# Will this change to a Trainium2 kernel pass its check?

The kernel runs 3 model parts in a row (unet, mamba780, pythia1b) on the 8 cores of one Trainium2 chip. It is written with Tile and Bass and kept as a source tree under src/, which a build step joins into one file. The check builds it, runs it in the instruction-level simulator with the race detector on, and compares the outputs with a reference. The source before the change passes.

## The change

~~~diff
--- a/src/mamba/output.py
+++ b/src/mamba/output.py
@@ -33,7 +33,7 @@
     mm.then_inc(k.sem("mo.pe24"), 1)
     a.wait_ge(k.sem("mo.pe24"), 1)
     a.copy(s["p24"][:], bank[0:96, :]).then_inc(k.sem("mo.p24"), 1)
-    here, sent = k.sem("mg.r24"), k.sem("mo.l")
+    here, sent = k.sem("mg.r24"), k.sem("mg.l")
     p.wait_ge(k.sem("mg.sq"), 1)
     to_all(k, s["ssg24"][:].unsqueeze(2), s["ssq"][128 - LAST : 128, 2:3], "R p i -> S p R i", here, sent)
     p.wait_ge(k.sem("mo.p24"), 1)
--- a/src/mamba/prep.py
+++ b/src/mamba/prep.py
@@ -1,6 +1,6 @@
 from src.common.consts import pick_table, second_table
-from src.common.kernel import ALU, BF
-from src.common.stream import RING, TURN, ring
+from src.common.kernel import ACT, ALU, BF
+from src.common.stream import loaded
 from src.common.turn import columns as turned, turn
 from src.mamba.config import FOLD, MASK
 from src.mamba.plan import L_BC, L_BCX, L_U, L_UX, L_Z, L_ZX, vectors
@@ -53,20 +53,33 @@
     for m in range(3):
         mm = v.tensor_scalar(s["dskip"][:, m], s["eye_bf"][:], s["skc"][:, m : m + 1], None, ALU.mult)
     mm.then_inc(k.sem("mp.dv"), 1)
+def scaled(k, eng, name, chunks):
+    w, done = k.sb[name], k.sem("mp.w" if eng is k.dve else "mp.wa")
+    for ch in chunks:
+        col = k.sb["gcol"][:, ch : ch + 1]
+        if eng is k.dve:
+            eng.tensor_scalar(w[:, ch], w[:, ch], col, None, ALU.mult).then_inc(done, 1)
+        else:
+            eng.activation(w[:, ch], w[:, ch], ACT.Identity, scale=col).then_inc(done, 1)
+def repeated(k, name):
+    w = k.sb[name]
+    for ch, x, rows in FOLD:
+        k.dve.scalar_tensor_tensor(w[0:rows, ch], w[0:rows, x], k.sb["gcol"][0:rows, x : x + 1], w[0:rows, ch], ALU.mult, ALU.add).then_inc(k.sem("mp.w"), 1)
 def gains(k):
-    s, v = k.sb, k.dve
+    for eng, loads in ((k.dve, (L_U, L_UX, L_BC, L_BCX)), (k.act, (L_Z, L_ZX))):
+        for i in loads:
+            eng.wait_ge(*loaded(k, i))
+    k.act.wait_ge(k.sem("mp.dv"), 3)
+    scaled(k, k.dve, "wub", range(10))
+    scaled(k, k.act, "wz", range(10))
+    k.dve.wait_ge(k.sem("mp.w"), 10)
+    repeated(k, "wub")
+def late_gains(k):
+    v, w = k.dve, k.sb["wdt"][:, 0:10]
     v.wait_ge(k.sem("w.dt"), 16 * 6)
-    for i in (L_Z, L_ZX, L_U, L_UX, L_BC, L_BCX):
-        v.wait_ge(ring(k, i), TURN * (i // RING + 1))
-    done = k.sem("mp.w")
-    for n, name in enumerate(("wub", "wz", "wdt")):
-        w = s[name]
-        if name == "wdt":
-            v.tensor_tensor(w[:, 0:10], w[:, 0:10], s["gcol"][:, 0:10].unsqueeze(2).to_broadcast([128, 10, 6]), ALU.mult).then_inc(done, 1)
-        else:
-            for ch in range(10):
-                v.tensor_scalar(w[:, ch], w[:, ch], s["gcol"][:, ch : ch + 1], None, ALU.mult).then_inc(done, 1)
-        v.wait_ge(done, 14 * n + (1 if name == "wdt" else 10))
-        for ch, x, rows in FOLD:
-            v.scalar_tensor_tensor(w[0:rows, ch], w[0:rows, x], s["gcol"][0:rows, x : x + 1], w[0:rows, ch], ALU.mult, ALU.add).then_inc(done, 1)
+    v.tensor_tensor(w, w, k.sb["gcol"][:, 0:10].unsqueeze(2).to_broadcast([128, 10, 6]), ALU.mult).then_inc(k.sem("mp.w"), 1)
+    v.wait_ge(k.sem("mp.w"), 15)
+    repeated(k, "wdt")
+    v.wait_ge(k.sem("mp.wa"), 10)
+    repeated(k, "wz")
 
--- a/src/mamba/proj.py
+++ b/src/mamba/proj.py
@@ -9,7 +9,7 @@
 def dt(k, bank):
     y, w = k.sb["yT"], k.sb["wdt"]
     k.pe.wait_ge(k.sem("un.y"), 4)
-    k.pe.wait_ge(k.sem("mp.w"), 33)
+    k.pe.wait_ge(k.sem("mp.w"), 23)
     for i in range(3):
         whole(k, bank[:, 6 * i : 6 * i + 6], lambda ch: y[:, ch, 128 * i : 128 * i + 128], lambda ch: w[:, ch], k.sem("mj.pe"))
 def channels(k, bank, at):
--- a/src/mamba/rows.py
+++ b/src/mamba/rows.py
@@ -1,4 +1,4 @@
-from src.common.exchange import deal, to_rank0
+from src.common.exchange import GAIN, deal, on_rank0_wait, to_rank0
 from src.common.kernel import ALU, AXIS
 from src.common.roots import by_pool
 from src.mamba.config import CH, EPS, INNER, ROWS
@@ -74,4 +74,7 @@
     for dst, src in moves(0):
         k.act.dma_start(out=dst, in_=src).then_inc(k.sem(f"mo.own{j}"), 16)
     to_rank0(k, moves, f"mo.rows{j}")
+def stored(k, j):
+    k.pool.wait_ge(k.sem(f"mo.own{j}"), 48)
+    on_rank0_wait(k, f"mo.rows{j}", GAIN, f"y1.{j}")
 
--- a/src/schedule.py
+++ b/src/schedule.py
@@ -56,6 +56,7 @@
     k.pe.wait_ge(k.sem("un.h"), 8)
     warm(k, 14, k.ps[5])
     output.project(k)
+    prep.late_gains(k)
     p_prep.columns(k, k.ps[5])
     p_prep.keys(k, (k.ps[0], k.ps[1]), k.ps[7])
 def mamba_stream(k, y0):
@@ -145,14 +146,16 @@
     load_table(k, SQRT)
     rows.partial_pe(k, 4, b[3], (k.sem("mg.out"), 3))
     rows.copy(k, 4, b[3])
-def pythia_layer(k):
+def pythia_layer(k, y1):
     b = k.ps
     k.sp.wait_ge(k.sem("mo.xp"), 1)
     k.sp.wait_ge(k.sem("mg.r24"), 64)
     stream.issue(k, pythia.L_PO, pythia.out(k) + pythia.down(k, 1))
     m_output.sum24(k, b[6])
+    rows.partial_send(k, 0)
     rows.partial_pe(k, 5, b[1], (k.sem("mg.t"), 3))
     rows.copy(k, 5, b[1])
+    rows.partial_send(k, 1)
     p_norm.mean(k, b[6][:, 312:336])
     rows.partial_pe(k, 6, b[2], (k.sem("mg.t"), 4))
     rows.copy(k, 6, b[2])
@@ -169,14 +172,13 @@
         p_qkv.project(k, i, out)
     rows.copy(k, 7, b[7])
     rows.copy(k, 8, b[5])
+    rows.partial_send(k, 2)
+    on_rank0_wait(k, "un.rows", GAIN, "y0.ok")
     k.pe.wait_ge(*rows.copied(k, 3))
     p_qkv.finish(k, b[4][:, 0:96], b[6][:, 0:48], b[0])
     k.pe.wait_ge(*rows.copied(k, 5))
     p_attention.scores(k, b[3], b[1])
     p_attention.softmax(k, b[1])
-    k.pool.wait_ge(*stream.loaded(k, pythia.L_DN1))
-    for j in range(3):
-        rows.partial_send(k, j)
     ffn.up(k, b[0], range(0, 4))
     k.pe.wait_ge(k.sem("pq.dv"), 3)
     p_attention.turn(k, b[3], b[4])
@@ -184,27 +186,24 @@
     ffn.up(k, b[0], range(4, 8))
     load_table(k, GELU)
     ffn.gelu(k, b[0])
+    for j, bank in ((0, b[2]), (1, b[7])):
+        rows.finish(k, j, bank, rows.copied(k, 8))
+        rows.send(k, y1[j], j)
     p_output.partial(k, b[1])
     p_output.send(k, b[1])
-    on_rank0_wait(k, "un.rows", GAIN, "y0.ok")
 def last_rows(k, y1):
     b = k.ps
-    rows.finish(k, 0, b[2], rows.copied(k, 8))
-    rows.send(k, y1[0], 0)
-    rows.finish(k, 1, b[5])
-    rows.send(k, y1[1], 1)
-    rows.finish(k, 2, b[7])
+    rows.finish(k, 2, b[5])
+    rows.send(k, y1[2], 2)
     p_output.reduce_dve(k)
-    rows.send(k, y1[2], 2)
+    rows.stored(k, 0)
+    rows.stored(k, 1)
     p_output.rows(k, b[0])
-    for j in range(3):
-        k.pool.wait_ge(k.sem(f"mo.own{j}"), 48)
-        on_rank0_wait(k, f"mo.rows{j}", GAIN, f"y1.{j}")
+    rows.stored(k, 2)
     k.pool.wait_ge(k.sem("po.y"), 16)
     for n in range(5):
         k.pool.wait_ge(k.sem(f"agl{n}"), PIECES)
-    k.pool.wait_ge(k.sem("mg.l"), 16 * 6)
-    k.pool.wait_ge(k.sem("mo.l"), 64)
+    k.pool.wait_ge(k.sem("mg.l"), 16 * 10)
     k.pool.wait_ge(k.sem("mr.l"), 16 * 3)
     sends_done(k, 4)
 def store(k, out, dram):
@@ -222,7 +221,7 @@
     with arena.section(k, "mamba", [("y0.ok", [y0]), *((f"y1.{j}", [y1[j]]) for j in range(3))]):
         mamba_stream(k, y0)
         mamba_layer(k, y0)
-        pythia_layer(k)
+        pythia_layer(k, y1)
         last_rows(k, y1)
         k.sp.wait_ge(*stream.loaded(k, pythia.L_DN1))
     with k.tc.manual_schedule(engines={mybir.EngineType.SP}):
~~~

## Review

The change moves sends, splits the gain scaling over two engines and merges the semaphore mo.l into mg.l. What order do the stages have in src/schedule.py before the change?

~~~text
$ cat -n src/schedule.py | sed -n '1,80p'
1	from concourse import mybir
2	from src.common import arena, stream
3	from src.common.exchange import GAIN, PIECES, arrival, on_rank0_wait, sends_done
4	from src.common.kernel import BF
5	from src.common.warm import warm
6	from src.common.tables import EXP, GELU, SILU, SQRT, load_table
7	from src.mamba import conv as m_conv, decay, gate, norm, output as m_output, plan as mamba, prep, proj, rows, ssd
8	from src.pythia import attention as p_attention, ffn, norm as p_norm, output as p_output, plan as pythia, prep as p_prep, qkv as p_qkv
9	from src.unet import attention, conv, load, output, plan as unet
10	from src.unet.config import TAPS
11	def after_sends(k, n, *engs):
12	    for eng in engs:
13	        eng.wait_ge(k.sem(f"agl{n}"), PIECES)
14	def after_gather(k, n, *engs):
15	    for eng in engs:
16	        eng.wait_ge(arrival(k, n, "B"), 16 * (n // 2 + 1))
17	def unet_layer(k):
18	    load.dmas(k)
19	    stream.issue(k, unet.L_C1, unet.taps(k, 1, TAPS[:2]))
20	    q, key = unet.query_key(k, "q"), unet.query_key(k, "k")
21	    load.turn(k)
22	    prep.columns_begin(k)
23	    rows.squares_begin(k)
24	    prep.masks(k)
25	    conv.block1(k)
26	    load.late_dmas(k)
27	    after_gather(k, 0, k.act)
28	    stream.issue_by(k.act, k.sem("w.mo"), mamba.output_loads(k))
29	    prep.dmas(k)
30	    warm(k, 27, k.ps[7])
31	    conv.convolve1(k)
32	    after_gather(k, 0, k.sp)
33	    stream.issue(k, unet.L_C2, unet.taps(k, 2, TAPS) + q[:1])
34	    conv.block2(k)
35	    after_sends(k, 1, k.sp, k.act)
36	    stream.issue(k, unet.L_K, key[:1] + q[1:] + key[1:])
37	    stream.issue_by(k.act, k.sem("w.v"), unet.value(k))
38	    stream.issue_by(k.act, k.sem("w.o"), unet.out(k))
39	    warm(k, 25, k.ps[0])
40	    conv.convolve2(k)
41	    after_sends(k, 1, k.pool)
42	    stream.issue_by(k.pool, k.sem("w.qkv"), pythia.attention(k, "q"))
43	    conv.block3(k)
44	    after_gather(k, 2, k.sp)
45	    stream.issue(k, mamba.L_U, mamba.loads(k))
46	    stream.issue(k, pythia.L_KP, pythia.early(k))
47	    after_gather(k, 2, k.pool)
48	    stream.issue_by(k.pool, k.sem("w.dt"), mamba.dt_loads(k))
49	    stream.issue_by(k.pool, k.sem("w.qkv"), pythia.attention(k, "v"))
50	    prep.columns(k, k.ps[7])
51	    prep.diagonals(k)
52	    warm(k, 24, k.ps[5])
53	    attention.run(k, p_prep.dmas)
54	    conv.send(k, 3, "gB")
55	    prep.gains(k)
56	    k.pe.wait_ge(k.sem("un.h"), 8)
57	    warm(k, 14, k.ps[5])
58	    output.project(k)
59	    p_prep.columns(k, k.ps[5])
60	    p_prep.keys(k, (k.ps[0], k.ps[1]), k.ps[7])
61	def mamba_stream(k, y0):
62	    after_gather(k, 4, k.sp)
63	    stream.issue(k, pythia.L_VP, pythia.values(k) + pythia.up(k, 0) + pythia.up(k, 1))
64	    output.own_rows(k, y0)
65	    k.sp.wait_ge(k.sem("mj.pe"), 8)
66	    stream.issue(k, pythia.L_DN0, pythia.down(k, 0))
67	def mamba_layer(k, y0):
68	    b = k.ps
69	    k.pe.wait_ge(k.sem("pk.ac"), 6)
70	    output.turn_rows(k)
71	    norm.squares(k)
72	    proj.first(k, (b[3], b[1], b[2]))
73	    proj.dt(k, b[0])
74	    norm.sums(k, b[7])
75	    proj.channels(k, b[4], 128)
76	    decay.steps(k, b[0])
77	    proj.channels(k, b[5], 256)
78	    decay.cumulate(k, b[0])
79	    decay.fades(k, 0, b[7])
80	    norm.spread(k, b[6])
~~~

The same file holds the later stages that the change reorders. What stands on each engine around the moved sends in the second half of src/schedule.py?

~~~text
$ cat -n src/schedule.py | sed -n '81,160p'
81	    m_conv.pad(k)
82	    decay.fades(k, 1, b[0])
83	    for x in (2, 0, 1, 3, 4):
84	        m_conv.scale(k, x)
85	    decay.fades(k, 2, b[7])
86	    m_conv.taps(k, 0)
87	    decay.fades(k, 3, b[0])
88	    m_conv.taps(k, 1)
89	    decay.fades(k, 4, b[7])
90	    proj.gate(k, b[6], 2, "mn.dv", 2)
91	    gate.copy_z(k, 2, b[6])
92	    k.pool.wait_ge(k.sem("mj.pe"), 6)
93	    rows.residual(k)
94	    output.send_rows(k, y0)
95	    stream.issue_by(k.pool, k.sem("w.qkv"), pythia.attention(k, "k"))
96	    rows.repeat(k)
97	    for x in (2, 3, 4):
98	        m_conv.taps(k, x)
99	    load_table(k, SILU)
100	    for x in range(5):
101	        m_conv.activate(k, x)
102	    ssd.link(k, b[7])
103	    proj.gate(k, b[6], 1, "mg.z", 1)
104	    gate.copy_z(k, 1, b[6])
105	    ssd.turn(k)
106	    ssd.values(k)
107	    k.pe.wait_ge(k.sem("mf.ac"), 16)
108	    proj.gate(k, b[6], 0, "mg.z", 2)
109	    gate.copy_z(k, 0, b[6])
110	    gate.silu(k, 2)
111	    k.pe.wait_ge(k.sem("mf.ac"), 18)
112	    ssd.states(k, b[7], b[0])
113	    for c in (1, 0):
114	        gate.silu(k, c)
115	    ssd.inside(k, 2, b[4])
116	    rows.spread(k, 0, b[1])
117	    rows.spread(k, 1, b[2])
118	    ssd.carried(k, 2, b[7])
119	    gate.gate(k, 2, b[4])
120	    ssd.inside(k, 1, b[5])
121	    ssd.carried_pe(k, 1, b[0])
122	    ssd.inside(k, 0, b[3])
123	    rows.spread(k, 2, b[1], (k.sem("mr.rx"), 1))
124	    gate.turn(k, 2, b[6])
125	    ssd.carried_dve(k, 1, b[0])
126	    m_output.partial24(k, b[7])
127	    k.pe.wait_ge(k.sem("mg.t"), 2)
128	    k.pe.wait_ge(k.sem("ms.dv"), 13)
129	    m_output.residual_rows(k, b[4], b[6])
130	    gate.gate(k, 1, b[5])
131	    rows.partial_pe(k, 0, b[7], (k.sem("mo.p24"), 1))
132	    rows.partial_pe(k, 1, b[5], (k.sem("mg.dv"), 2))
133	    p_prep.gains(k)
134	    rows.copy(k, 0, b[7])
135	    rows.copy(k, 1, b[5])
136	    m_output.residual_turn(k, b[0])
137	    gate.turn(k, 1, b[1])
138	    gate.gate(k, 0, b[3])
139	    rows.partial_pe(k, 2, b[4], (k.sem("mo.x"), 3))
140	    gate.turn(k, 0, b[2])
141	    rows.copy(k, 2, b[4])
142	    rows.squares_send(k)
143	    rows.partial_pe(k, 3, b[0], (k.sem("mo.x"), 4))
144	    rows.copy(k, 3, b[0])
145	    load_table(k, SQRT)
146	    rows.partial_pe(k, 4, b[3], (k.sem("mg.out"), 3))
147	    rows.copy(k, 4, b[3])
148	def pythia_layer(k):
149	    b = k.ps
150	    k.sp.wait_ge(k.sem("mo.xp"), 1)
151	    k.sp.wait_ge(k.sem("mg.r24"), 64)
152	    stream.issue(k, pythia.L_PO, pythia.out(k) + pythia.down(k, 1))
153	    m_output.sum24(k, b[6])
154	    rows.partial_pe(k, 5, b[1], (k.sem("mg.t"), 3))
155	    rows.copy(k, 5, b[1])
156	    p_norm.mean(k, b[6][:, 312:336])
157	    rows.partial_pe(k, 6, b[2], (k.sem("mg.t"), 4))
158	    rows.copy(k, 6, b[2])
159	    rows.squares_scale(k)
160	    p_norm.variance(k, b[6][:, 336:360])
~~~

The remaining part holds the end of pythia_layer, last_rows and the sections. In which order do they run before the change?

~~~text
$ cat -n src/schedule.py | sed -n '161,240p'
161	    load_table(k, EXP)
162	    rows.partial_pe(k, 7, b[7], rows.copied(k, 0))
163	    rows.partial_pe(k, 8, b[5], rows.copied(k, 1))
164	    p_norm.affine(k, 0, "ha")
165	    p_norm.affine(k, 1, "hm")
166	    p_output.begin(k)
167	    k.pe.wait_ge(*rows.copied(k, 2))
168	    for i, out in enumerate((b[4][:, 0:48], b[4][:, 48:96], b[6][:, 0:48])):
169	        p_qkv.project(k, i, out)
170	    rows.copy(k, 7, b[7])
171	    rows.copy(k, 8, b[5])
172	    k.pe.wait_ge(*rows.copied(k, 3))
173	    p_qkv.finish(k, b[4][:, 0:96], b[6][:, 0:48], b[0])
174	    k.pe.wait_ge(*rows.copied(k, 5))
175	    p_attention.scores(k, b[3], b[1])
176	    p_attention.softmax(k, b[1])
177	    k.pool.wait_ge(*stream.loaded(k, pythia.L_DN1))
178	    for j in range(3):
179	        rows.partial_send(k, j)
180	    ffn.up(k, b[0], range(0, 4))
181	    k.pe.wait_ge(k.sem("pq.dv"), 3)
182	    p_attention.turn(k, b[3], b[4])
183	    p_attention.mix(k, b[6])
184	    ffn.up(k, b[0], range(4, 8))
185	    load_table(k, GELU)
186	    ffn.gelu(k, b[0])
187	    p_output.partial(k, b[1])
188	    p_output.send(k, b[1])
189	    on_rank0_wait(k, "un.rows", GAIN, "y0.ok")
190	def last_rows(k, y1):
191	    b = k.ps
192	    rows.finish(k, 0, b[2], rows.copied(k, 8))
193	    rows.send(k, y1[0], 0)
194	    rows.finish(k, 1, b[5])
195	    rows.send(k, y1[1], 1)
196	    rows.finish(k, 2, b[7])
197	    p_output.reduce_dve(k)
198	    rows.send(k, y1[2], 2)
199	    p_output.rows(k, b[0])
200	    for j in range(3):
201	        k.pool.wait_ge(k.sem(f"mo.own{j}"), 48)
202	        on_rank0_wait(k, f"mo.rows{j}", GAIN, f"y1.{j}")
203	    k.pool.wait_ge(k.sem("po.y"), 16)
204	    for n in range(5):
205	        k.pool.wait_ge(k.sem(f"agl{n}"), PIECES)
206	    k.pool.wait_ge(k.sem("mg.l"), 16 * 6)
207	    k.pool.wait_ge(k.sem("mo.l"), 64)
208	    k.pool.wait_ge(k.sem("mr.l"), 16 * 3)
209	    sends_done(k, 4)
210	def store(k, out, dram):
211	    with k.tc.If(k.rank(k.sp) == 0):
212	        k.nc.sync.dma_start(out=out, in_=dram)
213	def run(k):
214	    arena.place(k, unet.PLAN)
215	    arena.place(k, mamba.PLAN)
216	    arena.place(k, pythia.PLAN)
217	    arena.banks(k)
218	    y0 = k.nc.dram_tensor("y0_rows", [512, 1280], BF)
219	    y1 = [k.nc.dram_tensor(f"y1_rows{j}", [128, 1536], BF) for j in range(3)]
220	    with arena.section(k, "unet"):
221	        unet_layer(k)
222	    with arena.section(k, "mamba", [("y0.ok", [y0]), *((f"y1.{j}", [y1[j]]) for j in range(3))]):
223	        mamba_stream(k, y0)
224	        mamba_layer(k, y0)
225	        pythia_layer(k)
226	        last_rows(k, y1)
227	        k.sp.wait_ge(*stream.loaded(k, pythia.L_DN1))
228	    with k.tc.manual_schedule(engines={mybir.EngineType.SP}):
229	        for half in (slice(0, 640), slice(640, 1280)):
230	            store(k, k.outs[0][:, half], y0[:, half])
231	        for j, i in enumerate(rows.BLOCKS):
232	            store(k, k.outs[1][128 * i : 128 * i + 128], y1[j][:, :])
233	        k.nc.sync.dma_start(out=k.outs[2], in_=k.sb["y2row"][:])
~~~

The row exchange is moved by the change. Which waits and increments do partial_send, finish, send and copied hold in src/mamba/rows.py?

~~~text
$ cat -n src/mamba/rows.py | sed -n '1,80p'
1	from src.common.exchange import deal, to_rank0
2	from src.common.kernel import ALU, AXIS
3	from src.common.roots import by_pool
4	from src.mamba.config import CH, EPS, INNER, ROWS
5	BLOCKS = (2, 1, 0)
6	WHO = "ddadaaaaa"
7	def residual(k):
8	    s, p = k.sb, k.pool
9	    p.wait_ge(k.sem("un.y"), 4)
10	    deal(k, s["rx"][:, :, 0:1280], s["xt"][:, 0:3], "R (S a) i c -> S a i (R c)", k.sem("mr.x"), k.sem("mg.l"))
11	def repeat(k):
12	    k.pool.wait_ge(k.sem("mr.x"), 16)
13	    k.pool.tensor_copy(k.sb["rx"][:, :, 1280:CH], k.sb["rx"][:, :, 0:256]).then_inc(k.sem("mr.dup"), 1)
14	def spread(k, j, bank, *waits):
15	    s, i = k.sb, BLOCKS[j]
16	    for wait in ((k.sem("mr.dup"), 1), *waits):
17	        k.pe.wait_ge(*wait)
18	    for n in range(3):
19	        mm = k.pe.matmul(bank[32 * n : 32 * n + 32, :], s["eye_bf"][0:ROWS, 0:32], s["rx"][:, i, 512 * n : 512 * n + 512], tile_position=(0, 32 * n))
20	    mm.then_inc(k.sem("mr.sp"), 1)
21	    k.act.wait_ge(k.sem("mr.sp"), j + 1)
22	    k.act.copy(s["rxs"][:, i], bank[0:96, :]).then_inc(k.sem("mr.rx"), 1)
23	def squares_begin(k):
24	    k.pool.memset(k.sb["ssr"][:], 1.0)
25	def squares_send(k):
26	    k.pool.wait_ge(k.sem("mg.sq"), 3)
27	    for n in range(3):
28	        deal(k, k.sb["ssr"][32 * n : 32 * n + ROWS], k.sb["ssq"][:], "R (S a) i -> S a R i", k.sem("mr.s"), k.sem("mg.l"))
29	def squares_scale(k):
30	    v, dv, rs = k.dve, k.sem("mr.dv"), k.sb["rs"][:]
31	    v.wait_ge(k.sem("mr.s"), 48)
32	    v.tensor_reduce(rs, k.sb["ssr"][:].rearrange("p r i -> p i r"), AXIS.X, ALU.add).then_inc(dv, 1)
33	    v.wait_ge(dv, 1)
34	    v.tensor_scalar(rs, rs, 1.0 / INNER, EPS, ALU.mult, ALU.add).then_inc(dv, 1)
35	    k.pool.wait_ge(dv, 2)
36	    by_pool(k, rs).then_inc(k.sem("mr.pool"), 1)
37	def copied(k, x):
38	    return k.sem(f"mr.e{WHO[x]}"), WHO[: x + 1].count(WHO[x])
39	def partial_pe(k, x, bank, *waits):
40	    s, pe, i, n = k.sb, k.pe, BLOCKS[x // 3], x % 3
41	    for wait in ((k.sem("mg.t"), 2 + x // 3), *waits):
42	        pe.wait_ge(*wait)
43	    for m in range(3):
44	        mm = pe.matmul(bank[:], s["gT"][:, m, 128 * i : 128 * i + 128], s["wor"][:, m, 512 * n : 512 * n + 512], start=(m == 0), stop=(m == 2))
45	    mm.then_inc(k.sem("mr.pe"), 1)
46	def copy(k, x, bank):
47	    j, n = x // 3, x % 3
48	    eng = {"a": k.act, "d": k.dve}[WHO[x]]
49	    dst = (k.sb["pb"][:, j] if j < 2 else k.sb["pb2"][:])[:, 512 * n : 512 * n + 512]
50	    eng.wait_ge(k.sem("mr.pe"), x + 1)
51	    (eng.copy if WHO[x] == "a" else eng.tensor_copy)(dst, bank[:]).then_inc(copied(k, x)[0], 1)
52	def partial_send(k, j):
53	    k.pool.wait_ge(k.sem("mg.r24"), 64)
54	    for x in range(3 * j, 3 * j + 3):
55	        k.pool.wait_ge(*copied(k, x))
56	    src = k.sb["pb"][:, j] if j < 2 else k.sb["pb2"][:]
57	    deal(k, k.sb["rb"][:, BLOCKS[j]], src, "R (S a) c -> S (R a) c", k.sem(f"mr.r{j}"), k.sem("mr.l"))
58	def finish(k, j, bank, *waits):
59	    s, pe, v, i = k.sb, k.pe, k.dve, BLOCKS[j]
60	    for wait in ((k.sem(f"mr.r{j}"), 16), *waits):
61	        pe.wait_ge(*wait)
62	    for n in range(3):
63	        mm = pe.matmul(bank[32 * n : 32 * n + 32, :], s["pick"][:, 0:32], s["rb"][:, i, 512 * n : 512 * n + 512], tile_position=(0, 32 * n))
64	    mm.then_inc(k.sem("mr.fin"), 1)
65	    for wait in ((k.sem("mr.fin"), j + 1), (k.sem("mr.pool"), 1), (k.sem("mr.rx"), 3)):
66	        v.wait_ge(*wait)
67	    v.scalar_tensor_tensor(s["yb"][0:96, i], bank[0:96, :], s["rs"][:, i : i + 1], s["rxs"][:, i], ALU.mult, ALU.add).then_inc(k.sem("mr.y"), 1)
68	def send(k, dram, j):
69	    out = dram.rearrange("(s a) c -> s a c", s=8)
70	    def moves(r):
71	        return [(out[r, :, 512 * n : 512 * n + 512], k.sb["yb"][32 * n : 32 * n + ROWS, BLOCKS[j]]) for n in range(3)]
72	    k.pool.wait_ge(k.sem("mr.y"), j + 1)
73	    k.act.wait_ge(k.sem("mr.y"), j + 1)
74	    for dst, src in moves(0):
75	        k.act.dma_start(out=dst, in_=src).then_inc(k.sem(f"mo.own{j}"), 16)
76	    to_rank0(k, moves, f"mo.rows{j}")
~~~

The semaphore mo.l is replaced by mg.l in one place. Who else increments or waits on mo.l, mg.l, mp.w, mp.dv and mg.sq?

~~~text
$ grep -rnE '"(mo\.l|mg\.l|mp\.w|mp\.wa|mp\.dv|mg\.sq|mr\.l)"|mo\.l|mp\.w' src
src/mamba/proj.py:6:    k.pe.wait_ge(k.sem("mp.w"), 14)
src/mamba/proj.py:12:    k.pe.wait_ge(k.sem("mp.w"), 33)
src/mamba/output.py:36:    here, sent = k.sem("mg.r24"), k.sem("mo.l")
src/mamba/output.py:37:    p.wait_ge(k.sem("mg.sq"), 1)
src/mamba/decay.py:6:    a.wait_ge(k.sem("mp.dv"), 5)
src/mamba/rows.py:10:    deal(k, s["rx"][:, :, 0:1280], s["xt"][:, 0:3], "R (S a) i c -> S a i (R c)", k.sem("mr.x"), k.sem("mg.l"))
src/mamba/rows.py:26:    k.pool.wait_ge(k.sem("mg.sq"), 3)
src/mamba/rows.py:28:        deal(k, k.sb["ssr"][32 * n : 32 * n + ROWS], k.sb["ssq"][:], "R (S a) i -> S a R i", k.sem("mr.s"), k.sem("mg.l"))
src/mamba/rows.py:57:    deal(k, k.sb["rb"][:, BLOCKS[j]], src, "R (S a) c -> S (R a) c", k.sem(f"mr.r{j}"), k.sem("mr.l"))
src/mamba/gate.py:24:        a.wait_ge(k.sem("mg.sq"), 2 - c)
src/mamba/gate.py:25:    a.activation(s["sqj"][:], s["mg"][:, c], ACT.Square, accum_out=s["ssq"][:, c : c + 1]).then_inc(k.sem("mg.sq"), 1)
src/mamba/prep.py:10:    k.dve.memset(k.sb["mvrow"][:], 0.0).then_inc(k.sem("mp.dv"), 1)
src/mamba/prep.py:15:    k.act.wait_ge(k.sem("mp.dv"), 1)
src/mamba/prep.py:27:    s, pe, v, tp, dv = k.sb, k.pe, k.dve, k.sem("mp.pe"), k.sem("mp.dv")
src/mamba/prep.py:50:    v.wait_ge(k.sem("mp.dv"), 7)
src/mamba/prep.py:55:    mm.then_inc(k.sem("mp.dv"), 1)
src/mamba/prep.py:61:    done = k.sem("mp.w")
src/pythia/output.py:34:    deal(k, s["rv"][:], s["po"][:].rearrange("p c t -> p (c t)"), "R p (S f) -> S p R f", k.sem("po.r"), k.sem("mg.l"))
src/pythia/output.py:49:    to_all(k, s["y2row"][:], s["y2s"][:], "R p c -> S p (R c)", k.sem("po.y"), k.sem("mg.l"))
src/schedule.py:206:    k.pool.wait_ge(k.sem("mg.l"), 16 * 6)
src/schedule.py:207:    k.pool.wait_ge(k.sem("mo.l"), 64)
src/schedule.py:208:    k.pool.wait_ge(k.sem("mr.l"), 16 * 3)
~~~

mg.l has five producers with rows.py line 28 looping three times; wz is now scaled under mp.wa. Hazards: PSUM banks b[2], b[7], b[5] in finish; pb, rb, yb memory reused by earlier sends; a gate wait on wz; Pool and Act queue order; mg.l counts. Where does src/mamba/plan.py place the tiles?

~~~text
$ cat -n src/mamba/plan.py | sed -n '1,80p'
1	from concourse import bass
2	from src.common.arena import pack
3	from src.common.kernel import BF, F32, P
4	from src.mamba.config import BC, CH, CHUNKS, EXTRA, HEADS, LAST, MINE, ROWS, U, WIDTH
5	from src.unet.plan import LOADS as UNET_LOADS
6	KC = CHUNKS + EXTRA
7	PLAN = pack("CONST", 4096, [("tri", (P, 128), F32), ("ones_f", (P, 128), F32), ("mask4", (P, 512), BF), ("mask_f", (P, 512), F32)])
8	PLAN += pack("MW", 0, [("wub", (P, KC, WIDTH), BF), ("wz", (P, KC, MINE), BF), ("wdt", (P, KC, HEADS), BF)])
9	PLAN += pack("CONST", 1632, [("tri_bf", (P, 128), BF), ("dah", (P, 18), BF), ("dal", (P, 18), BF), ("gT24", (P, 3, 32), BF)])
10	PLAN += pack("MO", 0, [("wor", (P, 3, CH), BF)])
11	PLAN += pack("UG", 0, [("rx", (ROWS, 3, CH), BF), ("r24", (96, 2, CH), BF), ("link", (P, 384), BF), ("put2", (P, 2, 128), BF), ("pb", (P, 2, CH), BF),
12	                       ("ssg24", (LAST, 8), F32), ("ssr", (96, 8, 3), F32)])
13	PLAN += pack("UG", 9216, [("yb", (P, 3, 512), BF)])
14	PLAN += pack("UG", 15360, [("p24", (96, 512), BF)])
15	PLAN += pack("MA", 7680, [("rb", (P, 3, CH), BF)])
16	PLAN += pack("UA", 6400, [
17	    ("E", (P, 18, 128), BF), ("vald", (P, 3, MINE), BF), ("vald2", (P, 2, MINE), BF), ("S1", (P, MINE), BF), ("S2", (P, MINE), BF),
18	    ("ysum", (P, 2, MINE), F32)])
19	PLAN += pack("UA", 19456, [("wcol", (P, 10), BF), ("pick", (P, 80), BF)])
20	PLAN += pack("UA", 2560, [("xrow", (LAST, CH), BF), ("xres", (P, 12, LAST), BF)])
21	PLAN += pack("MA", 0, [("sq", (P, CHUNKS, 384), BF)])
22	PLAN += pack("MA", 0, [("sz", (P, 3, MINE), BF), ("mg", (P, 3, MINE), BF), ("gT", (P, 3, 384), BF), ("sqj", (P, MINE), BF)])
23	PLAN += pack("MA", 7680, [("Rb", (P, 384), F32), ("uS", (P, 5, 392), BF), ("valT", (P, 3, 384), BF), ("putT", (P, 384), BF), ("getT", (P, 384), BF)])
24	PLAN += pack("MA", 16992, [
25	    ("dg", (P, 20, 128), BF), ("dskip", (P, 3, 128), BF), ("mvrow", (17, 128), BF), ("trow", (4, 640), BF), ("brow3", (1, 18), BF),
26	    ("gcol", (P, 17), F32), ("tapc", (P, 20), F32), ("b18", (P, 18), F32), ("skc", (P, 3), F32), ("rst", (P, 3), F32),
27	    ("dx", (P, 18), F32), ("dl", (P, 18), F32), ("dt", (P, 18), F32), ("da", (P, 18), F32), ("na", (P, 6), F32), ("nrl", (P, 18), F32),
28	    ("tot", (P, 18), F32), ("er", (P, 18), F32), ("de", (P, 18), F32), ("et", (P, 18), F32), ("ssq", (P, 3), F32),
29	    ("rs", (96, 3), F32), ("rs24", (24, 1), F32), ("pickx", (P, 80), F32)])
30	PLAN += pack("UG", 12288, [("pb2", (P, CH), BF)])
31	PLAN += pack("MA", 16992, [("rxs", (96, 3, 512), BF)])
32	FIRST = UNET_LOADS
33	L_U, L_UX, L_BC, L_BCX, L_Z, L_ZX, L_KP = range(FIRST, FIRST + 7)
34	LOADS = FIRST + 7
35	def _rows(dst, src):
36	    by = src.rearrange("(r q) n -> r q n", q=160)
37	    return [(dst[:, 0:8], src.rearrange("(r q) n -> q r n", q=160)[0:128])] + [(dst[:, 8 + h], by[:, 128 + h : 160 : 2]) for h in range(2)]
38	def _extra(dst, src):
39	    last = src[1408:1440].rearrange("(c h) n -> c h n", h=2)
40	    return [(dst[:, 10], src[1280:1408]), (dst[0:96, 11], src[1440:1536]), (dst[0:16, 12:14], last)]
41	def loads(k):
42	    wub, w = k.sb["wub"], {x: k.ins[f"mamba780_w_{x}"] for x in "zu"}
43	    mine = w["u"][:, bass.ds(k.rank(k.sp) * MINE, MINE)]
44	    out = []
45	    for dst, src in ((wub[:, :, U:BC], mine), (wub[:, :, BC:WIDTH], w["u"][:, 3072:3328]), (k.sb["wz"], w["z"])):
46	        out += [_rows(dst, src[0:1280]), _extra(dst, src)]
47	    return out
48	def dt_loads(k):
49	    dst, src = k.sb["wdt"], k.ins["mamba780_w_dt"]
50	    return _rows(dst, src[0:1280]) + _extra(dst, src)
51	def output_loads(k):
52	    by = k.ins["mamba780_w_o"].rearrange("(m p) n -> p m n", p=128)
53	    return [(k.sb["wor"][:, m], by[:, m]) for m in range(3)]
54	def vectors(k):
55	    s, ins = k.sb, {x: k.ins[f"mamba780_{x}"] for x in ("g_a", "taps", "dt_bias", "a_log", "skip", "g_o")}
56	    g, r = ins["g_a"], s["mvrow"]
57	    by = g[0:1280].rearrange("(r q) -> r q", q=160)
58	    out = [(r[0:8, :], by[:, 0:128], False)]
59	    out += [(r[8 + h : 9 + h, :].rearrange("o (r c) -> o r c", r=8), by[:, 128 + h : 160 : 2].unsqueeze(0), True) for h in range(2)]
60	    out += [(r[10:11, :], g[1280:1408].unsqueeze(0), False), (r[11:12, 0:96], g[1440:1536].unsqueeze(0), False)]
61	    out += [(r[12 + h : 13 + h, 0:16], g[1408 + h : 1440 : 2].unsqueeze(0), True) for h in range(2)]
62	    out += [(r[14:17, :], ins["g_o"].rearrange("(m p) -> m p", p=128), False)]
63	    mine = ins["taps"][:, bass.ds(k.rank(k.act) * MINE, MINE)]
64	    out += [(s["trow"][:, 0:384], mine, False), (s["trow"][:, 384:640], ins["taps"][:, 3072:3328], False)]
65	    return out + [(s["brow3"][:, 6 * i : 6 * i + 6], ins[x].unsqueeze(0), False) for i, x in enumerate(("dt_bias", "a_log", "skip"))]
~~~

rb starts at MA 7680 with 3 x 1536 x 2 = 9216 bytes, over Rb, uS, valT, putT and getT; yb and pb2 lie over r24 (UG 9216 to 15360). The sends now come earlier, with peers writing rb. Which pythia tiles does src/pythia/plan.py put over these ranges?

~~~text
$ cat -n src/pythia/plan.py | sed -n '1,75p'
1	from src.common.arena import pack
2	from src.common.kernel import BF, F32, P
3	from src.mamba.plan import L_KP, LOADS as MAMBA_LOADS
4	from src.pythia.config import CHUNKS, HEAD, NROWS, OWN, TOK, UP
5	PLAN = pack("PK", 0, [("kT", (P, 2, TOK, 128), BF), ("pwq", (P, CHUNKS, HEAD), BF), ("pwk", (P, CHUNKS, HEAD), BF), ("pwv", (P, CHUNKS, HEAD), BF),
6	                      ("vp", (P, TOK, HEAD), BF)])
7	PLAN += pack("MA", 0, [("kp", (P, TOK, HEAD), BF)])
8	PLAN += pack("UW", 0, [("wup", (P, CHUNKS, 128 * UP), BF)])
9	PLAN += [("wdown", (P, UP, 2048), BF, "MW", 0), ("pwo", (P, 2, 2048), BF, "MW", 32768)]
10	PLAN += pack("SPARE", 3584, [("prow", (NROWS, 128), BF), ("pcol", (P, NROWS), F32), ("rot", (64, 64), BF)])
11	PLAN += pack("UA", 1280, [("y2row", (TOK, 2048), BF)])
12	PLAN += pack("UA", 6400, [
13	    ("xT", (P, CHUNKS, TOK), BF), ("ha", (P, CHUNKS, TOK), BF), ("hm", (P, CHUNKS, TOK), BF), ("pgain", (P, 4, CHUNKS, TOK), BF), ("pt1", (P, CHUNKS, TOK), BF),
14	    ("xf", (P, OWN, TOK), F32), ("xsq", (P, OWN, TOK), BF), ("xh", (P, OWN, TOK), BF), ("rsb", (P, TOK), F32), ("lnm", (P, TOK), F32), ("lnr", (P, TOK), F32),
15	    ("dgs", (TOK, TOK), F32), ("qk", (P, 2, 2, TOK), BF), ("vT", (P, 2, TOK), F32), ("prod", (P, 2, TOK), F32), ("sS", (P, TOK), F32),
16	    ("pe1", (TOK, 130), BF), ("pT", (P, TOK), BF), ("dg2", (TOK, 2, TOK), F32), ("rp", (P, 2, TOK), F32), ("mixT", (P, 2, TOK), BF),
17	    ("upb", (P, UP, TOK), F32), ("hid", (P, UP, TOK), BF), ("eye8", (P, 128), BF)])
18	PLAN += pack("MA", 0, [("rv", (P, 8, 2 * TOK), F32), ("po", (P, CHUNKS, TOK), F32), ("ysl", (P, 2, TOK), F32),
19	                          ("y2s", (TOK, HEAD), BF), ("smx", (TOK, 4), F32)])
20	L_VP, L_UP0, L_UP1, L_DN0, L_PO, L_DN1 = range(MAMBA_LOADS, MAMBA_LOADS + 6)
21	def _thirds(dst, src, cuts):
22	    return [(dst[:, a:b], src[:, a:b]) for a, b in zip(cuts, cuts[1:])]
23	def _rows(x):
24	    return x.rearrange("(k p) n -> p k n", p=128)
25	def early(k):
26	    past = k.ins["pythia1b_k_past"].rearrange("b o s e -> s (b o) e")
27	    return [_thirds(k.sb["kp"], past, (0, 8, 16, 24))]
28	def attention(k, names):
29	    return [(k.sb[f"pw{x}"][:], _rows(k.ins[f"pythia1b_w_{x}"])) for x in names]
30	def values(k):
31	    return [_thirds(k.sb["vp"], k.ins["pythia1b_v_past"].rearrange("b o s e -> s (b o) e"), (0, 8, 16, 24))]
32	def up(k, half):
33	    cuts = (0, 3, 6, 8) if half == 0 else (8, 11, 14, 16)
34	    return [_thirds(k.sb["wup"], _rows(k.ins["pythia1b_w_up"]), cuts)]
35	def down(k, half):
36	    cuts = (0, 2, 3, 4) if half == 0 else (4, 6, 7, 8)
37	    return [_thirds(k.sb["wdown"], _rows(k.ins["pythia1b_w_down"]), cuts)]
38	def out(k):
39	    o, w = _rows(k.ins["pythia1b_w_o"]), k.sb["pwo"]
40	    return [[(w[:, 0], o[:, 0]), (w[:, 1, 0:1024], o[:, 1, 0:1024]), (w[:, 1, 1024:2048], o[:, 1, 1024:2048])]]
~~~

The pythia plan puts rv, po, ysl and y2s at MA 0, wdown over wub at MW 0, and xT onwards at UA 6400. Which mp.dv count says that gcol is complete, for the new scaling on the Activation engine?

~~~text
$ cat -n src/mamba/prep.py | sed -n '1,73p'
1	from src.common.consts import pick_table, second_table
2	from src.common.kernel import ALU, BF
3	from src.common.stream import RING, TURN, ring
4	from src.common.turn import columns as turned, turn
5	from src.mamba.config import FOLD, MASK
6	from src.mamba.plan import L_BC, L_BCX, L_U, L_UX, L_Z, L_ZX, vectors
7	NVEC = 13
8	def columns_begin(k):
9	    k.dve.memset(k.sb["prow"][:], 0.0)
10	    k.dve.memset(k.sb["mvrow"][:], 0.0).then_inc(k.sem("mp.dv"), 1)
11	def dmas(k):
12	    ld = k.sem("mp.ld")
13	    table = k.nc.inline_tensor(second_table(), name="second_table")
14	    pick = k.nc.inline_tensor(pick_table(), name="pick_table")
15	    k.act.wait_ge(k.sem("mp.dv"), 1)
16	    for dst, src, slow in vectors(k):
17	        k.act.dma_start(out=dst, in_=src, allow_slow_non_contiguous=slow).then_inc(ld, 16)
18	    k.act.dma_start(out=k.sb["tri"][:], in_=table[:, :]).then_inc(ld, 16)
19	    k.act.dma_start(out=k.sb["pickx"][:], in_=pick[:, :]).then_inc(ld, 16)
20	def masks(k):
21	    k.pool.memset(k.sb["ones_f"][:], 1.0)
22	    m = k.sb["mask_f"][:].rearrange("p (i t) -> p i t", i=4)
23	    k.pool.memset(m, 0.0).then_inc(k.sem("mp.pool"), 1)
24	    k.pool.wait_ge(k.sem("mp.pool"), 1)
25	    k.pool.affine_select(m, m, pattern=[[0, 4], [1, 128]], compare_op=ALU.is_ge, fill=MASK, base=0, channel_multiplier=-1).then_inc(k.sem("mp.pool"), 1)
26	def columns(k, bank):
27	    s, pe, v, tp, dv = k.sb, k.pe, k.dve, k.sem("mp.pe"), k.sem("mp.dv")
28	    b = bank[:].bitcast(BF)
29	    pe.wait_ge(k.sem("mp.ld"), 16 * (NVEC + 2))
30	    turn(k, [(b[:, 0:17], s["mvrow"][:]), *zip(turned(b[:, 32:52], 5, 4), turned(s["trow"][:], 5))])
31	    pe.matmul(bank[:, 64:82], s["ones_bf"][0:1, :], s["brow3"][:]).then_inc(tp, 1)
32	    v.memset(s["wcol"][:], 1.0)
33	    v.wait_ge(tp, 1)
34	    v.wait_ge(k.sem("mp.pool"), 2)
35	    v.tensor_copy(s["mask4"][:], s["mask_f"][:]).then_inc(dv, 1)
36	    v.tensor_copy(s["gcol"][:], b[:, 0:17]).then_inc(dv, 1)
37	    v.tensor_copy(s["tapc"][:], b[:, 32:52]).then_inc(dv, 1)
38	    v.tensor_copy(s["b18"][:], bank[:, 64:82]).then_inc(dv, 1)
39	    v.wait_ge(dv, 5)
40	    v.tensor_copy(s["skc"][0:64, :], s["b18"][0:64, 12:18:2])
41	    v.tensor_copy(s["skc"][64:128, :], s["b18"][64:128, 13:18:2]).then_inc(dv, 1)
42	    v.wait_ge(dv, 6)
43	    v.memset(s["wcol"][:, 0:1], 2.0)
44	    v.memset(s["wcol"][0:96, 1:2], 2.0)
45	    v.memset(s["wcol"][0:16, 8:10], 2.0)
46	    v.tensor_copy(s["tri_bf"][:], s["tri"][:])
47	    v.tensor_copy(s["pick"][:], s["pickx"][:]).then_inc(dv, 1)
48	def diagonals(k):
49	    s, v = k.sb, k.dve
50	    v.wait_ge(k.sem("mp.dv"), 7)
51	    for i in range(20):
52	        v.tensor_scalar(s["dg"][:, i], s["eye_bf"][:], s["tapc"][:, i : i + 1], None, ALU.mult)
53	    for m in range(3):
54	        mm = v.tensor_scalar(s["dskip"][:, m], s["eye_bf"][:], s["skc"][:, m : m + 1], None, ALU.mult)
55	    mm.then_inc(k.sem("mp.dv"), 1)
56	def gains(k):
57	    s, v = k.sb, k.dve
58	    v.wait_ge(k.sem("w.dt"), 16 * 6)
59	    for i in (L_Z, L_ZX, L_U, L_UX, L_BC, L_BCX):
60	        v.wait_ge(ring(k, i), TURN * (i // RING + 1))
61	    done = k.sem("mp.w")
62	    for n, name in enumerate(("wub", "wz", "wdt")):
63	        w = s[name]
64	        if name == "wdt":
65	            v.tensor_tensor(w[:, 0:10], w[:, 0:10], s["gcol"][:, 0:10].unsqueeze(2).to_broadcast([128, 10, 6]), ALU.mult).then_inc(done, 1)
66	        else:
67	            for ch in range(10):
68	                v.tensor_scalar(w[:, ch], w[:, ch], s["gcol"][:, ch : ch + 1], None, ALU.mult).then_inc(done, 1)
69	        v.wait_ge(done, 14 * n + (1 if name == "wdt" else 10))
70	        for ch, x, rows in FOLD:
71	            v.scalar_tensor_tensor(w[0:rows, ch], w[0:rows, x], s["gcol"][0:rows, x : x + 1], w[0:rows, ch], ALU.mult, ALU.add).then_inc(done, 1)
~~~

The wait for mp.w in proj.dt drops from 33 to 23. Which waits do the gate and channel matmuls have on wz and wub?

~~~text
$ cat -n src/mamba/proj.py | sed -n '1,40p'
1	from src.common.project import pieces, whole
2	from src.mamba.config import BC, MINE, U
3	from src.mamba.norm import GATHER
4	def first(k, banks):
5	    y, w = k.sb["yT"], k.sb["wub"]
6	    k.pe.wait_ge(k.sem("mp.w"), 14)
7	    pieces(k, GATHER, 48, 256, 384, [
8	        (bank, lambda ch, at=at: w[:, ch, at : at + 128], lambda ch, a, b: y[:, ch, a:b], k.sem("mj.pe")) for bank, at in zip(banks, (U, BC, BC + 128))])
9	def dt(k, bank):
10	    y, w = k.sb["yT"], k.sb["wdt"]
11	    k.pe.wait_ge(k.sem("un.y"), 4)
12	    k.pe.wait_ge(k.sem("mp.w"), 33)
13	    for i in range(3):
14	        whole(k, bank[:, 6 * i : 6 * i + 6], lambda ch: y[:, ch, 128 * i : 128 * i + 128], lambda ch: w[:, ch], k.sem("mj.pe"))
15	def channels(k, bank, at):
16	    whole(k, bank[:, 0:384], lambda ch: k.sb["wub"][:, ch, U + at : U + at + 128], lambda ch: k.sb["yT"][:, ch], k.sem("mj.pe"))
17	def gate(k, bank, i, sem, value):
18	    y, w = k.sb["yT"], k.sb["wz"]
19	    k.pe.wait_ge(k.sem(sem), value)
20	    whole(k, bank[:, 0:MINE], lambda ch: y[:, ch, 128 * i : 128 * i + 128], lambda ch: w[:, ch], k.sem("mj.pe"))
~~~

The r24 exchange is the base of the peer guard. What do partial24 and sum24 wait for and write in src/mamba/output.py?

~~~text
$ cat -n src/mamba/output.py | sed -n '1,80p'
1	from src.common.exchange import to_all
2	from src.common.kernel import ALU, AXIS, BF
3	from src.common.roots import by_act
4	from src.common.turn import columns, turn
5	from src.mamba.config import EPS, INNER, LAST
6	def residual_rows(k, bank_a, bank_b):
7	    s, a = k.sb, k.act
8	    wide, fold, x = bank_a[:].bitcast(BF), bank_b[:].bitcast(BF), s["xrow"]
9	    rows = columns(wide[0:LAST], 8) + columns(fold[0:LAST], 2)
10	    turn(k, [(dst, s["yT"][:, ch, 384 - LAST : 384]) for ch, dst in enumerate(rows)]).then_inc(k.sem("mo.xp"), 1)
11	    by = x[:, 0:1280].rearrange("p (r q) -> p r q", q=160)
12	    a.wait_ge(k.sem("mo.xp"), 1)
13	    a.copy(by[:, :, 0:128], wide[0:LAST, 0:1024].rearrange("p (r q) -> p r q", q=128))
14	    for h in range(2):
15	        a.copy(by[:, :, 128 + h : 160 : 2], fold[0:LAST, 128 * h : 128 * h + 128].rearrange("p (r c) -> p r c", r=8)).then_inc(k.sem("mo.x"), 1)
16	    a.wait_ge(k.sem("mo.x"), 2)
17	    a.copy(x[:, 1280:1536], x[:, 0:256]).then_inc(k.sem("mo.x"), 1)
18	def residual_turn(k, bank):
19	    s, pe, a, x = k.sb, k.pe, k.act, k.sb["xrow"]
20	    turned = bank[:].bitcast(BF)[:, 0 : 12 * LAST]
21	    pe.wait_ge(k.sem("mo.x"), 3)
22	    turn(k, zip(columns(turned, 12, LAST), columns(x[:], 12))).then_inc(k.sem("mo.xp"), 1)
23	    a.wait_ge(k.sem("mo.xp"), 2)
24	    a.copy(s["xres"][:].rearrange("p c t -> p (c t)"), turned).then_inc(k.sem("mo.x"), 1)
25	def partial24(k, bank):
26	    s, pe, a, p = k.sb, k.pe, k.act, k.pool
27	    pe.wait_ge(k.sem("w.mo"), 16 * 3)
28	    pe.wait_ge(k.sem("mg.t"), 1)
29	    for m in range(3):
30	        for n in range(3):
31	            mm = pe.matmul(bank[32 * n : 32 * n + 32, :], s["gT24"][:, m], s["wor"][:, m, 512 * n : 512 * n + 512], start=(m == 0), stop=(m == 2),
32	                           tile_position=(0, 32 * n))
33	    mm.then_inc(k.sem("mo.pe24"), 1)
34	    a.wait_ge(k.sem("mo.pe24"), 1)
35	    a.copy(s["p24"][:], bank[0:96, :]).then_inc(k.sem("mo.p24"), 1)
36	    here, sent = k.sem("mg.r24"), k.sem("mo.l")
37	    p.wait_ge(k.sem("mg.sq"), 1)
38	    to_all(k, s["ssg24"][:].unsqueeze(2), s["ssq"][128 - LAST : 128, 2:3], "R p i -> S p R i", here, sent)
39	    p.wait_ge(k.sem("mo.p24"), 1)
40	    for n in range(3):
41	        to_all(k, s["r24"][:, :, 512 * n : 512 * n + 512], s["p24"][32 * n : 32 * n + LAST, :], "R (h a) c -> S (R a) h c", here, sent, h=2)
42	def sum24(k, bank):
43	    s, pe, v, dv = k.sb, k.pe, k.dve, k.sem("mo.dv24")
44	    bank_s = bank[:, 12 * LAST : 13 * LAST]
45	    pe.wait_ge(k.sem("mg.r24"), 64)
46	    for ch in range(12):
47	        for h in range(2):
48	            mm = pe.matmul(bank[:, LAST * ch : LAST * ch + LAST], s["r24"][:, h, 128 * ch : 128 * ch + 128], s["pick"][0:96, 32 + 24 * h : 56 + 24 * h],
49	                           start=(h == 0), stop=(h == 1))
50	    mm.then_inc(k.sem("mo.pe24"), 1)
51	    v.wait_ge(k.sem("mg.r24"), 64)
52	    v.tensor_reduce(s["rs24"][:], s["ssg24"][:], AXIS.X, ALU.add).then_inc(dv, 1)
53	    v.wait_ge(dv, 1)
54	    v.tensor_scalar(s["dgs"][:], s["eye"][0:LAST, 0:LAST], s["rs24"][:], None, ALU.mult).then_inc(dv, 1)
55	    pe.wait_ge(dv, 2)
56	    pe.matmul(bank_s, s["ones_f"][0:LAST, :], s["dgs"][:]).then_inc(k.sem("mo.pe24"), 1)
57	    v.wait_ge(k.sem("mo.pe24"), 3)
58	    v.tensor_scalar(s["rsb"][:], bank_s, 1.0 / INNER, EPS, ALU.mult, ALU.add).then_inc(dv, 1)
59	    by_act(k, s["rsb"][:], dv, 3, k.sem("mo.rs"), 1)
60	    v.wait_ge(dv, 4)
61	    y = bank[:, 0 : 12 * LAST].rearrange("p (c t) -> p c t", t=LAST)
62	    v.tensor_tensor(s["xf"][:], y, s["rsb"][:].unsqueeze(1).to_broadcast([128, 12, LAST]), ALU.mult).then_inc(dv, 1)
63	    v.wait_ge(dv, 5)
64	    v.wait_ge(k.sem("mo.x"), 4)
65	    v.tensor_tensor(s["xT"][:, 0:12], s["xf"][:], s["xres"][:], ALU.add).then_inc(dv, 1)
~~~

gcol is the third increment of mp.dv, and 10+4+1+4+4=23. The old rb sends stood behind mr.s (all squares in); the new ones for j 0 and 1 stand ahead of that, behind mg.r24 and the copies of their block. Does src/mamba/ssd.py read valT or getT after partial24?

~~~text
$ cat -n src/mamba/ssd.py | sed -n '1,80p'
1	from src.common.kernel import ALU, BF
2	from src.mamba.config import HEAD, HEADS, MINE
3	def heads(ap):
4	    return ap.rearrange("p (h e) -> p h e", h=HEADS)
5	def over(col, c, n):
6	    return col[:, HEADS * c : HEADS * c + HEADS].unsqueeze(2).to_broadcast([128, HEADS, n])
7	def link(k, bank):
8	    s, pe, a, v = k.sb, k.pe, k.act, k.dve
9	    pe.wait_ge(k.sem("mc.ac"), 2)
10	    for c in range(3):
11	        t = slice(128 * c, 128 * c + 128)
12	        mm = pe.matmul(bank[:, t], s["putT"][:, t], s["getT"][:, t])
13	    mm.then_inc(k.sem("ms.pe"), 1)
14	    a.wait_ge(k.sem("ms.pe"), 1)
15	    a.copy(s["link"][:], bank[:, 0:384]).then_inc(k.sem("ms.ac"), 1)
16	    v.wait_ge(k.sem("ms.ac"), 1)
17	    for c in range(3):
18	        v.wait_ge(k.sem("mf.ac"), 6 * c + 6)
19	        e = s["E"][:, 6 * c : 6 * c + 6]
20	        v.tensor_tensor(e, e, s["link"][:, 128 * c : 128 * c + 128].unsqueeze(1).to_broadcast([128, HEADS, 128]), ALU.mult).then_inc(k.sem("ms.dv"), 1)
21	def turn(k):
22	    s, pe, sp = k.sb, k.pe, k.sem("ms.pe")
23	    b4, b5, eye = k.ps[4][:].bitcast(BF), k.ps[5][:].bitcast(BF), s["eye_bf"]
24	    pe.wait_ge(k.sem("mc.ac"), 5)
25	    for c in range(3):
26	        for m in range(3):
27	            dst = (b4[:, 512 * c : 512 * c + 384] if c < 2 else b5[:, 0:384])[:, 128 * m : 128 * m + 128]
28	            mm = pe.transpose(dst, s["valT"][:, m, 128 * c : 128 * c + 128], eye[:])
29	        if c == 1:
30	            mm.then_inc(sp, 1)
31	    for c in range(2):
32	        mm = pe.transpose(b5[:, 512 + 128 * c : 640 + 128 * c], s["putT"][:, 128 * c : 128 * c + 128], eye[:])
33	    mm.then_inc(sp, 1)
34	def values(k):
35	    s, v, a, sp, dv = k.sb, k.dve, k.act, k.sem("ms.pe"), k.sem("ms.dv")
36	    b4, b5 = k.ps[4][:].bitcast(BF), k.ps[5][:].bitcast(BF)
37	    a.wait_ge(sp, 3)
38	    a.copy(s["put2"][:].rearrange("p c n -> p (c n)"), b5[:, 512:768]).then_inc(k.sem("ms.ac"), 1)
39	    v.wait_ge(sp, 2)
40	    for c in range(2):
41	        v.tensor_tensor(heads(s["vald"][:, c]), heads(b4[:, 512 * c : 512 * c + 384]), over(s["dt"], c, HEAD), ALU.mult).then_inc(dv, 1)
42	    v.wait_ge(k.sem("md.ac"), 7)
43	    for c in range(2):
44	        v.wait_ge(dv, 4 + c)
45	        v.tensor_tensor(heads(s["vald2"][:, c]), heads(s["vald"][:, c]), over(s["de"], c, HEAD), ALU.mult).then_inc(dv, 1)
46	    v.wait_ge(k.sem("ms.ac"), 2)
47	    v.tensor_tensor(heads(s["vald"][:, 2]), heads(b5[:, 0:384]), over(s["dt"], 2, HEAD), ALU.mult).then_inc(dv, 1)
48	def states(k, bank1, bank2):
49	    s, pe, v, sp, dv = k.sb, k.pe, k.dve, k.sem("ms.pe"), k.sem("ms.dv")
50	    pe.wait_ge(dv, 7)
51	    pe.wait_ge(k.sem("ms.ac"), 2)
52	    for c, bank in enumerate((bank1, bank2)):
53	        pe.matmul(bank[:, 0:MINE], s["put2"][:, c], s["vald2"][:, c]).then_inc(sp, 1)
54	    v.wait_ge(sp, 4)
55	    v.tensor_copy(s["S1"][:], bank1[:, 0:MINE]).then_inc(dv, 1)
56	    v.tensor_tensor(heads(s["Rb"][:]), heads(bank1[:, 0:MINE]), over(s["et"], 1, HEAD), ALU.mult).then_inc(dv, 1)
57	    v.wait_ge(sp, 5)
58	    v.wait_ge(dv, 10)
59	    v.tensor_tensor(s["S2"][:], s["Rb"][:], bank2[:, 0:MINE], ALU.add).then_inc(dv, 1)
60	def inside(k, c, bank):
61	    s, pe = k.sb, k.pe
62	    pe.wait_ge(k.sem("ms.dv"), 8)
63	    for m in range(3):
64	        pe.matmul(bank[:, 128 * m : 128 * m + 128], s["valT"][:, m, 128 * c : 128 * c + 128], s["dskip"][:, m], start=(m == 0), stop=False, skip_group_check=True)
65	    for h in range(HEADS):
66	        mm = pe.matmul(bank[:, HEAD * h : HEAD * h + HEAD], s["E"][:, 6 * c + h], s["vald"][:, c, HEAD * h : HEAD * h + HEAD],
67	                       start=False, stop=(h == HEADS - 1), skip_group_check=True)
68	    mm.then_inc(k.sem("ms.pe"), 1)
69	def carried_pe(k, c, bank):
70	    k.pe.wait_ge(k.sem("ms.dv"), 11)
71	    k.pe.matmul(bank[:, 0:MINE], k.sb["getT"][:, 128 * c : 128 * c + 128], k.sb["S2" if c == 2 else "S1"][:]).then_inc(k.sem("ms.pe"), 1)
72	def carried_dve(k, c, bank):
73	    k.dve.wait_ge(k.sem("ms.pe"), 11 - 2 * c)
74	    k.dve.tensor_tensor(heads(k.sb["ysum"][:, c - 1]), heads(bank[:, 0:MINE]), over(k.sb["er"], c, HEAD), ALU.mult).then_inc(k.sem("ms.dv"), 1)
75	def carried(k, c, bank):
76	    carried_pe(k, c, bank)
77	    carried_dve(k, c, bank)
~~~

Reads of valT and getT (ssd.py lines 12, 28, 64 and 71) precede partial24 on PE, so mg.r24 orders rb, and finish uses drained banks. The y0.ok release now comes earlier on Pool. What do own_rows, send_rows and project in src/unet/output.py wait for and increment?

~~~text
$ cat -n src/unet/output.py | sed -n '1,70p'
1	from src.common.exchange import gather160, to_rank0
2	from src.common.kernel import ALU, BF
3	from src.common.project import folded, pieces
4	from src.common.turn import columns, turn
5	from src.unet.config import BO, CUT, MINE
6	def project(k):
7	    v, s, o, y, g, w, vec = k.dve, k.sb, k.sem("un.o"), k.sem("un.y"), k.sb["gB"], k.sb["wo"], k.sb["vec"]
8	    k.pe.wait_ge(k.sem("w.o"), 16 * 3)
9	    pieces(k, 3, 32, CUT, 512, [(k.ps[2], lambda ch: w[:, ch, 0:128], lambda ch, a, b: g[:, ch, a:b], o)])
10	    folded(k, k.ps[3], lambda ch: w[:, ch, 128:160], lambda ch, j: g[:, ch, 128 * j : 128 * j + 128], o)
11	    v.wait_ge(o, 1)
12	    v.scalar_tensor_tensor(s["x0"][:], k.ps[2][:], vec[:, BO, 0:1], s["xn0"][:], ALU.add, ALU.add).then_inc(y, 1)
13	    v.wait_ge(o, 2)
14	    v.scalar_tensor_tensor(s["x1"][:], k.ps[3][:, 0:128], vec[:, BO, 1:2], s["xn1"][:], ALU.add, ALU.add).then_inc(y, 1)
15	    gather160(k, 4, s["yT"], s["x0"][:, 0:384], s["x1"], CUT, y, 2)
16	def turn_rows(k):
17	    pe, v, s, o, y = k.pe, k.dve, k.sb, k.sem("un.o"), k.sem("un.y")
18	    bank = k.ps[0][:].bitcast(BF)
19	    pe.wait_ge(y, 2)
20	    turn(k, zip(columns(bank, 5), [*columns(s["x0"][:], 4), s["x1"][:]])).then_inc(o, 1)
21	    v.wait_ge(o, 3)
22	    v.tensor_copy(s["xt"][:, :, 0:128], bank[:, 0:512].rearrange("p (i c) -> p i c", i=4)).then_inc(y, 1)
23	    v.tensor_copy(s["xt"][:, :, 128:160], bank[:, 512:640].rearrange("p (j c) -> p j c", j=4)).then_inc(y, 1)
24	def rows_view(dram):
25	    return dram.rearrange("(i p) c -> p i c", p=128)
26	def own_rows(k, dram):
27	    k.sp.wait_ge(k.sem("un.y"), 4)
28	    k.sp.dma_start(out=rows_view(dram)[:, :, 0:MINE], in_=k.sb["xt"][:]).then_inc(k.sem("un.own"), 16)
29	def send_rows(k, dram):
30	    k.pool.wait_ge(k.sem("un.y"), 4)
31	    to_rank0(k, lambda r: [(rows_view(dram)[:, :, MINE * r : MINE * r + MINE], k.sb["xt"][:])], "un.rows")
~~~

Counts and banks close on the lines read; the order of own_rows against the store likely rests on SP order. Does the changed kernel pass?

## Verdict

1. Gains: mp.dv 3 is the gcol copy (prep.py 10, 35, 36). Activation waits for L_Z and L_ZX, then scales wz; DVE waits for mp.wa 10 before folding. mp.w counts 10+4 for wub, 1+4 for wdt, 4 for wz: 23. The PE wait in dt precedes the gate matmuls, so wz is ordered.
2. mg.l: rows.py 10 and 28 (three times), output.py's four, pythia/output.py 34 and 49 give 10 calls, 160, as the final wait asks. No other wait on it exists.
3. Weightiest risk: sends 0 and 1 left the shelter of mr.s, and peers write rb over uS, valT and getT (MA 7680 on). Each send waits for mg.r24 64, which includes the target's r24 send after mo.p24, after partial24 on PE. Its reads of valT and getT (ssd.py 12, 28, 64, 71) stand before that on PE; Rb is read before ms.dv 11. Closed.
4. rv over sz: po's send still follows squares_scale on Pool, hence mr.s 48. Closed.
5. Banks 2, 7, 5: finish 0 waits for copied 8, the last Activation copy. yb over r24: sum24 reads earlier on PE. Closed.
6. Queues: finish needs peers' early sends; un.rows needs send_rows, earlier on Pool. No cycle was found.
7. y0.ok moves earlier, but SP still waits for L_DN1 before the store. Likely unchanged.

Forecast: passes.

## The check

~~~text
tile_stack_unet_mamba780_pythia1b.py: 39 modules, 1879 lines
Relative error of output 0 in the simulator: 2.766e-03
Relative error of output 1 in the simulator: 4.697e-03
Relative error of output 2 in the simulator: 5.477e-03
1 passed
~~~

## What the pass rests on

The check passed, with errors of at most 5.477e-03. The guard is the Pool wait on mg.r24 in partial_send, rows.py. Without it, is the early send 0 into a peer's rb still ordered after that peer's reads of valT and getT?

The Pool wait for mg.r24 64 in partial_send tells a core that all peers have passed partial24 on PE, and with it their reads of valT and getT in the bytes that rb reuses. The change moved send 0 ahead of squares_scale, whose wait on mr.s gave a second guard. Send 1 likely stays covered, since partial 5 follows sum24 on PE, which waits for mg.r24 itself. Send 0 waits just for local copies 0 to 2, so its remote write to rb should race with a peer's PE reads of valT or getT.

~~~diff
--- a/src/mamba/rows.py
+++ b/src/mamba/rows.py
@@ -50,7 +50,6 @@
     eng.wait_ge(k.sem("mr.pe"), x + 1)
     (eng.copy if WHO[x] == "a" else eng.tensor_copy)(dst, bank[:]).then_inc(copied(k, x)[0], 1)
 def partial_send(k, j):
-    k.pool.wait_ge(k.sem("mg.r24"), 64)
     for x in range(3 * j, 3 * j + 3):
         k.pool.wait_ge(*copied(k, x))
     src = k.sb["pb"][:, j] if j < 2 else k.sb["pb2"][:]
~~~

Data race: the race detector should report a RaceCondition between the remote write of rb, block 2, from send 0 and a PE read of getT or valT on another core.

~~~text
tile_stack_unet_mamba780_pythia1b.py: 39 modules, 1878 lines
E   concourse.bass_interp.WorkerRaceCondition: Worker process crashed during simulation: 1 (exit code 1), 2 (exit code 1), 3 (exit code 1), 4 (exit code 1), 5 (exit code 1), 6 (exit code 1), 7 (exit code 1), 8 (exit code 1)
E   Worker 1 raised bass_rust.RaceCondition: Multi-core race on timed_kernel/rb_166: prior op issued by core 0, current op issued by core 2 (detected on core 0)
E   WRITE(timed_kernel/rb_166) without proper synchronization with prior op READ(timed_kernel/getT_186) which is core 0 PE instruction #1044, but this WRITE is only synchronized with core 0 PE instructions through #947.
E   Prior Instruction I-2323 :  PE Matmult wait:S[mc_ac]>=2 out=[dt.float32@bank7_set:[[512, 128], [1, 128]]] in=[dt.bfloat16@timed_kernel/getT_186_set:[[384, 128], [1, 128]], dt.bfloat16@timed_kernel/putT_185_set:[[384, 128], [1, 128]]] start_tensor_calc=True stop_tensor_calc=True tile_size=(128, 128) tile_position=(0, 0)  layer=timed_kernel
E   Current Instruction I-2655 :  PL RemoteDMABroadcastHostgenTriggerAnt wait:S[mr_ea]>=1 out=[dt.bfloat16@timed_kernel/rb_166_set+3072:[[4608, 128], [1, 1536]]] in=[dt.bfloat16@timed_kernel/pb_161_set:[[3072, 128], [1, 1536]]] contiguous_bytes=3072 remote_sem=210 remote_sem_name=mr_r0 local_sem_update=SyncUpdate(sync_type='semaphore', id=211, ant_name='mr_l', update_mode='sem-add-imm', update_value=16, update_reg=None) src_stride_d=4194304 src_stride_i=262144 src_stride_j=0 dst_stride_s=4194304 dst_stride_i=262144 dst_stride_j=0 dim_i=16 dim_j=1 dst_shared=False cce=0 cce_dtype=0 replica_group_size=8 port_peer_only=False  layer=timed_kernel
E   Prior READ AP: PhysicalAccessPattern(ap=[[384, 128], [1, 128]], offset=0, dtype=dt.bfloat16, dynamic_ap_info=None, memref='timed_kernel/getT_186', memsetref='timed_kernel/getT_186_set', shape_register=None, bass_ap=None)
E   Current WRITE AP: PhysicalAccessPattern(ap=[[4608, 16], [1, 1536]], offset=150528, dtype=dt.bfloat16, dynamic_ap_info=None, memref='timed_kernel/rb_166', memsetref='timed_kernel/rb_166_set', shape_register=None, bass_ap=None)
E   Shadow view of prior READ:1570
E   Shadow view of current WRITE:1683
E   Prior Instruction Traceback:
E     File "test_sim_stack_unet_mamba780_pythia1b.py", line 1161, in test_tile_stack_unet_mamba780_pythia1b
E       _rtest()
E     File "test_sim_stack_unet_mamba780_pythia1b.py", line 867, in test_tile_stack_unet_mamba780_pythia1b
E       _ret = tile_stack_unet_mamba780_pythia1b_kernel(tc, ins, outs)
E     File "src/main.py:9, in tile_stack_unet_mamba780_pythia1b_kernel
E       schedule__run(common_kernel__Kernel(tc, ins, outs))
E     File "src/schedule.py:223, in schedule__run
E       schedule__mamba_layer(k, y0)
E     File "src/schedule.py:103, in schedule__mamba_layer
E       mamba_ssd__link(k, b[7])
E     File "src/mamba/ssd.py:12, in mamba_ssd__link
E       mm = pe.matmul(bank[:, t], s["putT"][:, t], s["getT"][:, t])
E   Current Instruction Traceback:
E     File "test_sim_stack_unet_mamba780_pythia1b.py", line 1161, in test_tile_stack_unet_mamba780_pythia1b
E       _rtest()
E     File "test_sim_stack_unet_mamba780_pythia1b.py", line 867, in test_tile_stack_unet_mamba780_pythia1b
E       _ret = tile_stack_unet_mamba780_pythia1b_kernel(tc, ins, outs)
E     File "src/main.py:9, in tile_stack_unet_mamba780_pythia1b_kernel
E       schedule__run(common_kernel__Kernel(tc, ins, outs))
E     File "src/schedule.py:224, in schedule__run
E       schedule__pythia_layer(k, y1)
E     File "src/schedule.py:155, in schedule__pythia_layer
E       mamba_rows__partial_send(k, 0)
E     File "src/mamba/rows.py:56, in mamba_rows__partial_send
E       common_exchange__deal(k, k.sb["rb"][:, mamba_rows__BLOCKS[j]], src, "R (S a) c -> S (R a) c", k.sem(f"mr.r{j}"), k.sem("mr.l"))
E     File "src/common/exchange.py:7, in common_exchange__deal
E       return k.pool.remote_dma_broadcast_einops(dst, src, remote_sem=arrived, local_sem=local, rearrange=pattern)
E     File "concourse/bass.py", line 830, in remote_dma_broadcast_einops
E   (The other workers' errors are in this exception's `raised`, and on stderr.)
1 failed
~~~

## Why

The change moves partial_send 0 and 1 ahead of squares_scale, so on Pool they no longer follow its wait, which rests on mr.s. Their remote writes to rb land in bytes of MA that uS, valT, putT and getT also use. In src/mamba/rows.py, partial_send still waits for mg.r24 to reach 64, and each core issues its r24 sends after mo.p24, which follows the matmuls of partial24. The changed kernel passed. With that one wait removed, the detector reported a RaceCondition: core 2's send 0 wrote rb unordered with core 0's PE read of getT at ssd.py line 12. The runs do not isolate send 1, the gain counts or the merged mg.l.

In these runs, send 0 to a peer's rb held with the mg.r24 wait before it, and the early send raced without it.

Read before the verdict: src/schedule.py:1-80, src/schedule.py:81-160, src/schedule.py:161-240, src/mamba/rows.py:1-80, src/mamba/plan.py:1-80, src/pythia/plan.py:1-75, src/mamba/prep.py:1-73, src/mamba/proj.py:1-40, src/mamba/output.py:1-80, src/mamba/ssd.py:1-80, src/unet/output.py:1-70.
